# Will this change to a Trainium2 kernel pass its check?

The kernel runs 3 model parts in a row (ditxl, bertb, codegen350) on the 8 cores of one Trainium2 chip. It is written with Tile and Bass and kept as a source tree under src/, which a build step joins into one file. The check builds it, runs it in the instruction-level simulator with the race detector on, and compares the outputs with a reference. The source before the change passes.

## The change

~~~diff
--- a/src/bertb/layer.py
+++ b/src/bertb/layer.py
@@ -10,7 +10,6 @@
 DVE = "S0 S1 S2 T0 S3 T1 S4 T2 S5 T3 X0 T4 T5 X1"
 def run(c):
     loads.vectors(c)
-    loads.following(c)
     qkv.values_sp(c)
     loads.late(c)
     codegen.run(c)
@@ -30,8 +29,9 @@
     proj.pe(c)
     mlp.up_pe(c)
     mlp.down_pe(c)
+    prep.keys_pe(c, range(6))
     mlp.columns_pe(c)
-    prep.keys_pe(c, range(prep.FILLS))
+    prep.keys_pe(c, range(6, prep.FILLS))
     warm(c, 6, c.a["ck"][:, 0, :, :].rearrange("p h f -> p (h f)"), bank=6)
     preload(c, AF.Exp)
     for m in range(6):
--- a/src/bertb/loads.py
+++ b/src/bertb/loads.py
@@ -3,8 +3,8 @@
 from src.bertb.config import MY_T
 from src.bertb.plan import VECTORS
 from src.ditxl.loads import LOADS as BEFORE
-PARTS = {"up": 6, "q": 2, "k": 2, "v": 2, "o": 2, "next_up": 2, "next_down": 2, "down": 6}
-NAMES = [n for w in ("up", "q", "k", "v", "o", *VECTORS, "next_up", "next_down", "down") for n in (names(w, PARTS[w]) if w in PARTS else [w])]
+PARTS = {"up": 6, "q": 2, "k": 2, "v": 2, "o": 2, "down": 6}
+NAMES = [n for w in ("up", "q", "k", "v", "o", *VECTORS, "down") for n in (names(w, PARTS[w]) if w in PARTS else [w])]
 AT = {n: BEFORE + i for i, n in enumerate(NAMES)}
 LOADS = BEFORE + len(NAMES)
 KEYS = dict(zip(VECTORS, ("b_v", "b_o", "g_a", "b_a", "b_down", "g_m", "b_m")))
@@ -20,9 +20,6 @@
 def vectors(c):
     for n in VECTORS:
         issue(c, AT[n], c.a[n][:], c.x[f"bertb_{KEYS[n]}"][:].partition_broadcast(MY_T))
-def following(c):
-    for n in ("up", "down"):
-        issue_parts(c, AT, f"next_{n}", PARTS[f"next_{n}"], c.a[f"cw_{n}"][:], c.x[f"codegen350_w_{n}"][:, :].rearrange("(k p) c -> p k c", p=128))
 def late(c):
     c.sp.wait_ge(c.s.rx_k, PER_SEND)
     issue_parts(c, AT, "down", PARTS["down"], c.a["bw_down"][:], c.x["bertb_w_down"][:, :].rearrange("(k p) c -> p k c", p=128))
--- a/src/codegen350/attn.py
+++ b/src/codegen350/attn.py
@@ -65,7 +65,7 @@
 def back_pe(c):
     a, pe, s = c.a, c.pe, c.s
     pe.wait_ge(s.cs_dve, 4)
-    pe.wait_ge(s.cj_act, 1)
+    pe.wait_ge(s.cj_act, 2)
     for i in range(4):
         last = pe.transpose(back(c)[:, i, :], a["cp"][:, i].rearrange("p j b -> p (j b)"), a["id_b"][0:GROUPS, 0:GROUPS])
     last.then_inc(s.cv_pe, 1)
--- a/src/codegen350/layer.py
+++ b/src/codegen350/layer.py
@@ -17,12 +17,13 @@
     attn.values_pe(c)
     mlp.heads_pe(c)
     mlp.sum_pe(c)
+    qkv.rows(c, range(5, 8), True)
     qkv.act(c)
     mlp.up_act(c)
     preload(c, AF.Exp)
     attn.softmax_act(c)
     mlp.act(c)
-    qkv.rows_dve(c)
+    qkv.rows(c, range(5), False)
     qkv.dve(c)
     attn.softmax_dve(c)
     attn.values_dve(c)
--- a/src/codegen350/loads.py
+++ b/src/codegen350/loads.py
@@ -1,9 +1,9 @@
 from src.bertb.mlp import y_all
 from src.common.exchange import PER_SEND, PER_SHARED
-from src.common.stream import issue
+from src.common.stream import issue, issue_parts, names
 from src.bertb.loads import LOADS as BEFORE
 from src.codegen350.config import B, I, J
-NAMES = ["cos", "sin", "wq", "wk", "wv", "k0", "k1", "k2", "k3", "bd", "o0", "o1", "v0", "v1", "v2", "v3"]
+NAMES = ["cos", "sin", "wq", "wk", "wv", "k0", "k1", "k2", "k3", *names("up", 2), *names("down", 2), "bd", "o0", "o1", "v0", "v1", "v2", "v3"]
 AT = {n: BEFORE + i for i, n in enumerate(NAMES)}
 LOADS = BEFORE + len(NAMES)
 def cache(c, name, out, past):
@@ -18,6 +18,8 @@
     for i, n in enumerate("qkv"):
         issue(c, AT[f"w{n}"], a["cw"][:, i, :, :], x[f"codegen350_w_{n}"][:, :].rearrange("(k p) c -> p k c", p=128))
     cache(c, "k", a["ck"], x["codegen350_k_past"])
+    for n in ("up", "down"):
+        issue_parts(c, AT, n, 2, a[f"cw_{n}"][:], x[f"codegen350_w_{n}"][:, :].rearrange("(k p) c -> p k c", p=128))
     issue(c, AT["bd"], a["cbd"][:], x["codegen350_b_down"][:].partition_broadcast(B))
 def late(c):
     c.sp.wait_ge(c.s.bd_pe, 1)
--- a/src/codegen350/mlp.py
+++ b/src/codegen350/mlp.py
@@ -1,9 +1,8 @@
 from concourse import mybir
 from src.common import exchange
 from src.common.blocks import by_tiles
-from src.common.stream import landed
+from src.common.stream import landed, names
 from src.codegen350.config import B, COL_UP, D, HM, KT
-from src.bertb.loads import parts
 from src.codegen350.loads import AT
 AF, ALU = mybir.ActivationFunctionType, mybir.AluOpType
 WIDE = 512
@@ -11,8 +10,8 @@
 def at(n):
     return slice(WIDE * n, WIDE * n + WIDE)
 def up_pe(c):
-    for i in parts("next_up"):
-        c.pe.wait_ge(*landed(c, i))
+    for n in names("up", 2):
+        c.pe.wait_ge(*landed(c, AT[n]))
     c.pe.wait_ge(c.s.cj_dve, 1)
     outs = [c.a.bank(7)[:, B * m : B * m + B] for m in range(HM)]
     by_tiles(c.nc, outs, lambda m, k: c.a["cw_up"][:, k, 128 * m : 128 * m + 128], lambda m, k: c.a["chT"][:, k, :], KT).then_inc(c.s.cu_pe, 1)
@@ -29,8 +28,8 @@
         last = c.pool.tensor_tensor(c.a["cx"][:, lo:hi], c.a["crows"][:, src : src + hi - lo], c.a["cbd"][:, lo:hi], ALU.add)
     last.then_inc(c.s.cx_pool, 1)
 def down_pe(c):
-    for i in parts("next_down"):
-        c.pe.wait_ge(*landed(c, i))
+    for n in names("down", 2):
+        c.pe.wait_ge(*landed(c, AT[n]))
     c.pe.wait_ge(c.s.cu_act, 1)
     for n in (0, 1):
         for m in range(HM):
@@ -62,7 +61,7 @@
     v.tensor_copy(a["cslice"][:], a.bank(6)[0:B, 0:128]).then_inc(s.cd_dve, 1)
     v.wait_ge(s.cx_pool, 1)
     v.wait_ge(s.rx_sum, exchange.PER_SEND)
-    v.tensor_tensor(a["cy"][:], a["call"][:].rearrange("p r f -> p (r f)"), a["cx"][:], ALU.add).then_inc(s.cd_dve, 1)
+    result(c, v, 0)
 def send_parts(c):
     c.pool.wait_ge(c.s.cd_dve, 1)
     c.pool.wait_ge(c.s.cd_act, 1)
@@ -70,4 +69,10 @@
 def send_slice(c):
     c.pool.wait_ge(c.s.cd_dve, 2)
     exchange.gather(c, c.a["call"][:], c.a["cslice"][:], c.s.rx_sum)
+    c.pool.wait_ge(c.s.cx_pool, 1)
+    c.pool.wait_ge(c.s.rx_sum, exchange.PER_SEND)
+    result(c, c.pool, 1)
+def result(c, engine, n):
+    total = c.a["call"][:].rearrange("p r f -> p (r f)")[:, at(n)]
+    engine.tensor_tensor(c.a["cy"][:, at(n)], total, c.a["cx"][:, at(n)], ALU.add)
 
--- a/src/codegen350/qkv.py
+++ b/src/codegen350/qkv.py
@@ -3,24 +3,30 @@
 from src.common.stream import landed
 from src.codegen350.config import B, COL_B, COL_G, HALF, J, KT, SCALE, XT
 from src.codegen350.loads import AT
-ALU = mybir.AluOpType
+ALU, AF = mybir.AluOpType, mybir.ActivationFunctionType
 def heads(ps):
     return ps[:, 0 : 2 * B].rearrange("p (h b) -> p h b", h=2)
 def by_block(ap):
     return ap.rearrange("p (j i) -> p j i", j=J)
-def rows_dve(c):
-    c.dve.wait_ge(c.s.rx_x3, PER_SEND)
-    for k in range(KT):
+def rows(c, ks, on_act):
+    engine = c.act if on_act else c.dve
+    engine.wait_ge(c.s.rx_x3, PER_SEND)
+    for k in ks:
         at = HALF * (k % XT)
         g, b = (c.a["cols"][:, col + k : col + k + 1] for col in (COL_G, COL_B))
-        last = c.dve.tensor_scalar(c.a["chT"][:, k, :].rearrange("p (r t) -> p r t", r=2), c.a["bxT3_all"][:, 6:8, at : at + HALF], g, b, op0=ALU.mult, op1=ALU.add)
-    last.then_inc(c.s.cj_dve, 1)
+        out, src = c.a["chT"][:, k, :].rearrange("p (r t) -> p r t", r=2), c.a["bxT3_all"][:, 6:8, at : at + HALF]
+        if on_act:
+            last = c.act.activation(out, src, AF.Identity, bias=b, scale=g)
+        else:
+            last = c.dve.tensor_scalar(out, src, g, b, op0=ALU.mult, op1=ALU.add)
+    last.then_inc(c.s.cj_act if on_act else c.s.cj_dve, 1)
 def pe(c):
     a, pe = c.a, c.pe
     pe.wait_ge(*landed(c, AT["wv"]))
     pe.wait_ge(c.s.ct_pool, 2)
     pe.wait_ge(c.s.ct_dve, 1)
     pe.wait_ge(c.s.cj_dve, 1)
+    pe.wait_ge(c.s.cj_act, 1)
     q, kn, vn = heads(a.bank(0)), a.bank(5)[:, 0:B], a.bank(6)[:, 0:B]
     for k in range(KT):
         for out, w, opens in (
--- a/src/ditxl/layer.py
+++ b/src/ditxl/layer.py
@@ -39,6 +39,7 @@
     mod.first_pe(c)
     mod.pack_pe(c)
     ln1.columns_pe(c)
+    qkv.warm_pe(c)
     steps(c, ATTN_PE, {"Q": qkv.pair_pe, "V": qkv.value_pe, "S": attn.scores_pe, "T": attn.turn_pe, "M": mod.second_pe, "X": attn.mix_pe})
     warm(c, 8, c.a["dw_qkv"][:, 0, :, :].rearrange("p w e -> p (w e)"))
     gates.pe(c, (6, 7, 0))
--- a/src/ditxl/qkv.py
+++ b/src/ditxl/qkv.py
@@ -1,4 +1,5 @@
 from concourse import mybir
+from src.common.blocks import warm
 from src.common.stream import landed
 from src.ditxl.config import CHUNK, COL_K, E, KT, MY_E, SCALE
 from src.ditxl.loads import AT
@@ -6,6 +7,11 @@
 PAIRS = (6, 4, 6, 6)
 def ones(c):
     c.pool.memset(c.a["dv"][:, :, :, E : E + 1], 1.0).then_inc(c.s.q_pool, 1)
+def warm_pe(c):
+    c.pe.wait_ge(c.s.m_dve, 3)
+    for n in ("wq", "wk", "wv"):
+        c.pe.wait_ge(*landed(c, AT[n]))
+    warm(c, 8, c.a["dw_qkv"][:, 0, :, :].rearrange("p w e -> p (w e)"))
 def pair_pe(c, n):
     h, which = divmod(n, 2)
     if n == 0:
~~~

## Review

The diff moves the codegen350 feed-forward weight loads behind the key cache, drops a call in src/codegen350/mlp.py and splits the final sum there over two engines. Which waits and signals do up_pe, down_pe, send_slice and sum_pe have in that file, and does it raise cx_pool or cj_act?

~~~text
$ cat -n src/codegen350/mlp.py | sed -n '1,75p'
1	from concourse import mybir
2	from src.common import exchange
3	from src.common.blocks import by_tiles
4	from src.common.stream import landed
5	from src.codegen350.config import B, COL_UP, D, HM, KT
6	from src.bertb.loads import parts
7	from src.codegen350.loads import AT
8	AF, ALU = mybir.ActivationFunctionType, mybir.AluOpType
9	WIDE = 512
10	PARTS = (2, 3)
11	def at(n):
12	    return slice(WIDE * n, WIDE * n + WIDE)
13	def up_pe(c):
14	    for i in parts("next_up"):
15	        c.pe.wait_ge(*landed(c, i))
16	    c.pe.wait_ge(c.s.cj_dve, 1)
17	    outs = [c.a.bank(7)[:, B * m : B * m + B] for m in range(HM)]
18	    by_tiles(c.nc, outs, lambda m, k: c.a["cw_up"][:, k, 128 * m : 128 * m + 128], lambda m, k: c.a["chT"][:, k, :], KT).then_inc(c.s.cu_pe, 1)
19	def up_act(c):
20	    c.act.wait_ge(c.s.cu_pe, 1)
21	    for m in range(HM):
22	        bias = c.a["cols"][:, COL_UP + m : COL_UP + m + 1]
23	        last = c.act.activation(c.a["chidT"][:, m, :], c.a.bank(7)[:, B * m : B * m + B], AF.Gelu_apprx_tanh, bias=bias)
24	    last.then_inc(c.s.cu_act, 1)
25	def rows_pool(c):
26	    c.pool.wait_ge(c.s.cx_in, 16)
27	    c.pool.wait_ge(*landed(c, AT["bd"]))
28	    for lo, hi, src in ((0, 768, 0), (768, 1024, 0)):
29	        last = c.pool.tensor_tensor(c.a["cx"][:, lo:hi], c.a["crows"][:, src : src + hi - lo], c.a["cbd"][:, lo:hi], ALU.add)
30	    last.then_inc(c.s.cx_pool, 1)
31	def down_pe(c):
32	    for i in parts("next_down"):
33	        c.pe.wait_ge(*landed(c, i))
34	    c.pe.wait_ge(c.s.cu_act, 1)
35	    for n in (0, 1):
36	        for m in range(HM):
37	            c.pe.matmul(c.a.bank(PARTS[n])[0:B, :], c.a["chidT"][:, m, :], c.a["cw_down"][:, m, at(n)], start=m == 0, stop=False)
38	def heads_pe(c):
39	    for n in ("o0", "o1"):
40	        c.pe.wait_ge(*landed(c, AT[n]))
41	    c.pe.wait_ge(c.s.cv_dve, 3)
42	    for n in (0, 1):
43	        for h in (0, 1):
44	            last = c.pe.matmul(c.a.bank(PARTS[n])[0:B, :], c.a["cmixT"][:, h, :], c.a["cw_o"][:, h, at(n)], start=False, stop=h == 1)
45	        last.then_inc(c.s.cd_pe, 1)
46	def sum_pe(c):
47	    c.pe.wait_ge(c.s.rx_part, exchange.PER_SEND)
48	    ps = c.a.bank(6)[0:B, 0:128]
49	    for r in range(8):
50	        last = c.pe.matmul(ps, c.a["id_b"][0:B, 0:B], c.a["crecv"][:, r, :], start=r == 0, stop=r == 7)
51	    last.then_inc(c.s.cd_pe, 1)
52	def half(c, n):
53	    return c.a["cpart"][:, 4 * n : 4 * n + 4, :].rearrange("p s f -> p (s f)"), c.a.bank(PARTS[n])[0:B, :]
54	def act(c):
55	    c.act.wait_ge(c.s.cd_pe, 2)
56	    c.act.copy(*half(c, 1)).then_inc(c.s.cd_act, 1)
57	def dve(c):
58	    a, v, s = c.a, c.dve, c.s
59	    v.wait_ge(s.cd_pe, 1)
60	    v.tensor_copy(*half(c, 0)).then_inc(s.cd_dve, 1)
61	    v.wait_ge(s.cd_pe, 3)
62	    v.tensor_copy(a["cslice"][:], a.bank(6)[0:B, 0:128]).then_inc(s.cd_dve, 1)
63	    v.wait_ge(s.cx_pool, 1)
64	    v.wait_ge(s.rx_sum, exchange.PER_SEND)
65	    v.tensor_tensor(a["cy"][:], a["call"][:].rearrange("p r f -> p (r f)"), a["cx"][:], ALU.add).then_inc(s.cd_dve, 1)
66	def send_parts(c):
67	    c.pool.wait_ge(c.s.cd_dve, 1)
68	    c.pool.wait_ge(c.s.cd_act, 1)
69	    exchange.all_to_all(c, c.a["crecv"][:], c.a["cpart"][:], c.s.rx_part)
70	def send_slice(c):
71	    c.pool.wait_ge(c.s.cd_dve, 2)
72	    exchange.gather(c, c.a["call"][:], c.a["cslice"][:], c.s.rx_sum)
~~~

mlp.py shows that line 65 raises cd_dve a third time, that up_pe waits for cj_dve but not cj_act, and that rows_pool raises cx_pool; it shows no signal of cj_act. The new result raises nothing. Which lines of src/ wait for or raise cd_dve, cj_act, cj_dve and cx_in, and which touch cy, cx, crows and call?

~~~text
$ grep -rnE 'cd_dve|cj_act|cj_dve|cx_in|cx_pool|"cy"|"cx"|"crows"|"call"|rx_sum|rx_x3|cy\b' src
src/schedule.py:26:    nc.sync.dma_start(out=outs[2][:, :], in_=a["cy"][:])
src/bertb/mlp.py:65:    exchange.gather(c, a["bxT3_all"][:], a["bxT3"][:], s.rx_x3)
src/bertb/mlp.py:66:    g.wait_ge(s.rx_x3, exchange.PER_SEND)
src/codegen350/mlp.py:16:    c.pe.wait_ge(c.s.cj_dve, 1)
src/codegen350/mlp.py:26:    c.pool.wait_ge(c.s.cx_in, 16)
src/codegen350/mlp.py:29:        last = c.pool.tensor_tensor(c.a["cx"][:, lo:hi], c.a["crows"][:, src : src + hi - lo], c.a["cbd"][:, lo:hi], ALU.add)
src/codegen350/mlp.py:30:    last.then_inc(c.s.cx_pool, 1)
src/codegen350/mlp.py:60:    v.tensor_copy(*half(c, 0)).then_inc(s.cd_dve, 1)
src/codegen350/mlp.py:62:    v.tensor_copy(a["cslice"][:], a.bank(6)[0:B, 0:128]).then_inc(s.cd_dve, 1)
src/codegen350/mlp.py:63:    v.wait_ge(s.cx_pool, 1)
src/codegen350/mlp.py:64:    v.wait_ge(s.rx_sum, exchange.PER_SEND)
src/codegen350/mlp.py:65:    v.tensor_tensor(a["cy"][:], a["call"][:].rearrange("p r f -> p (r f)"), a["cx"][:], ALU.add).then_inc(s.cd_dve, 1)
src/codegen350/mlp.py:67:    c.pool.wait_ge(c.s.cd_dve, 1)
src/codegen350/mlp.py:71:    c.pool.wait_ge(c.s.cd_dve, 2)
src/codegen350/mlp.py:72:    exchange.gather(c, c.a["call"][:], c.a["cslice"][:], c.s.rx_sum)
src/codegen350/attn.py:18:    pe.wait_ge(c.s.cj_dve, 2)
src/codegen350/attn.py:23:    pe.wait_ge(c.s.cj_dve, 3)
src/codegen350/attn.py:68:    pe.wait_ge(s.cj_act, 1)
src/codegen350/plan.py:7:    "r4": [[("bxT3_stays", (128, 2304), BF), ("crows", (B, 768), BF), ("cbd", (B, D), BF)]],
src/codegen350/plan.py:16:        ("crecv", (B, 8, 128), BF), ("cslice", (B, 128), F32), ("call", (B, 8, 128), F32), 
src/codegen350/plan.py:17:        ("cx", (B, D), F32), ("cy", (B, D), BF),
src/codegen350/loads.py:24:    c.sp.wait_ge(c.s.rx_x3, PER_SEND)
src/codegen350/loads.py:31:    c.sp.dma_start(out=c.a["crows"][:], in_=y_all(c)[288:384, :]).then_inc(c.s.cx_in, 16)
src/codegen350/qkv.py:12:    c.dve.wait_ge(c.s.rx_x3, PER_SEND)
src/codegen350/qkv.py:17:    last.then_inc(c.s.cj_dve, 1)
src/codegen350/qkv.py:23:    pe.wait_ge(c.s.cj_dve, 1)
src/codegen350/qkv.py:42:    last.then_inc(c.s.cj_dve, 1)
src/codegen350/qkv.py:47:    last.then_inc(c.s.cj_dve, 1)
src/codegen350/qkv.py:50:    c.act.copy(c.a["cvn"][:], c.a.bank(6)[:, 0:B]).then_inc(c.s.cj_act, 1)
~~~

The diff also changes src/codegen350/layer.py, where rows is now called once on the activation engine and once on the vector engine. In which order do the engines, the tensor engine among them, run the parts of codegen350?

~~~text
$ cat -n src/codegen350/layer.py | sed -n '1,60p'
1	from concourse import mybir
2	from src.codegen350 import attn, loads, mlp, qkv
3	from src.common.blocks import preload
4	AF = mybir.ActivationFunctionType
5	SENDS = 17
6	def run(c):
7	    loads.rows(c)
8	    mlp.send_parts(c)
9	    mlp.rows_pool(c)
10	    mlp.send_slice(c)
11	    c.pool.wait_ge(c.s.tx, SENDS * c.pool.remote_dma_broadcast_local_sem_inc)
12	    qkv.pe(c)
13	    mlp.up_pe(c)
14	    attn.scores_pe(c)
15	    mlp.down_pe(c)
16	    attn.back_pe(c)
17	    attn.values_pe(c)
18	    mlp.heads_pe(c)
19	    mlp.sum_pe(c)
20	    qkv.act(c)
21	    mlp.up_act(c)
22	    preload(c, AF.Exp)
23	    attn.softmax_act(c)
24	    mlp.act(c)
25	    qkv.rows_dve(c)
26	    qkv.dve(c)
27	    attn.softmax_dve(c)
28	    attn.values_dve(c)
29	    mlp.dve(c)
~~~

The two results show the only then_inc on the final sum at mlp.py line 65, no wait for cd_dve 3 in src/, and cy being read at src/schedule.py line 26; layer.py runs qkv.pe before up_pe. The dropped increment and the new pool half of cy remain open. What orders line 26 after both halves?

~~~text
$ cat -n src/schedule.py | sed -n '1,40p'
1	from src.bertb import layer as bertb
2	from src.bertb.plan import PLAN as BERTB
3	from src.codegen350 import layer as codegen350
4	from src.codegen350.plan import PLAN as CODEGEN350
5	from src.common import consts
6	from src.common.arena import Arena
7	from src.common.exchange import PER_SHARED
8	from src.common.order import Ctx, section
9	from src.ditxl import layer as ditxl
10	from src.ditxl.plan import PLAN as DITXL
11	def program(tc, ins, outs):
12	    nc = tc.nc
13	    a = Arena(nc, [consts.PLAN, DITXL, BERTB, CODEGEN350])
14	    c = Ctx(tc, a, ins)
15	    with section(c, "ditxl"):
16	        ditxl.run(c)
17	    late = [(c.s.rx_y, PER_SHARED, "dy_dram"), (c.s.rx_y1, PER_SHARED, "by_dram")]
18	    with section(c, "bertb", late=late):
19	        bertb.run(c)
20	    y, by_owner = outs[0], a.made["dy_dram"][:, :].rearrange("(r h i) d -> h r i d", r=8, h=2)
21	    for half, lo in ((0, 384), (1, 0)):
22	        nc.sync.dma_start(out=y[lo : lo + 384, :].rearrange("(r i) d -> r i d", i=48), in_=by_owner[half])
23	    with section(c, "codegen350"):
24	        codegen350.run(c)
25	    nc.sync.dma_start(out=outs[1][:, :], in_=a.made["by_dram"][:, :])
26	    nc.sync.dma_start(out=outs[2][:, :], in_=a["cy"][:])
~~~

The grep gives src/codegen350/plan.py lines 7 to 17 for crows, cbd, call and cy. The moved weight loads write cw_up and cw_down, and the earlier write of chT may now meet another tile. In which regions are cw_up, cw_down, chT and ck placed?

~~~text
$ cat -n src/codegen350/plan.py | sed -n '1,50p'
1	from src.codegen350.config import B, D, GROUPS, HM, I, J, KT, TURNED
2	from src.common.arena import BF, F32
3	PLAN = {
4	    "r1": [[("ckT", (128, TURNED, 128), BF), ("crot", (128, 4, 32, 16), F32), ("cwq2", (128, 2, KT, 128), BF)]],
5	    "r2": [[("ck", (128, I, 2, 256), BF)]],
6	    "r3": [[("cw", (128, 3, KT, 128), BF), ("ccos", (128, 16), BF), ("csin", (128, 16), BF)]],
7	    "r4": [[("bxT3_stays", (128, 2304), BF), ("crows", (B, 768), BF), ("cbd", (B, D), BF)]],
8	    "r5": [[("cw_up", (128, KT, 512), BF), ("cw_down", (128, HM, D), BF), ("cw_o", (128, 2, D), BF)]],
9	    "r6": [[("cv", (128, I, 2, 256), BF)]],
10	    "act": [[
11	        ("chT", (128, KT, B), BF), 
12	        ("cqb", (128, 2, J, I, 2), BF), ("cprod", (128, J, 2, I), F32), ("cs", (128, GROUPS, 4), F32),
13	        ("cnmax", (GROUPS, J), F32), ("cnew", (GROUPS, J), F32), ("csum", (GROUPS, J), F32), ("crinv", (GROUPS, J), F32),
14	        ("cp", (GROUPS, 4, J, 32), BF), ("cpb", (128, 2, 2, J, GROUPS), BF), ("cnew_rows", (GROUPS, J, I), F32),
15	        ("cnew_v", (128, B), F32), ("cvn", (128, B), F32), ("cmixT", (128, 2, B), BF), ("chidT", (128, HM, B), BF), ("cpart", (B, 8, 128), BF),
16	        ("crecv", (B, 8, 128), BF), ("cslice", (B, 128), F32), ("call", (B, 8, 128), F32), 
17	        ("cx", (B, D), F32), ("cy", (B, D), BF),
18	    ]],
19	}
~~~

The earlier grep lists the signals of cj_dve but not the callers of the loads. The load order on the sync queue decides whether landed counts still match and whether writes start too early. Where are landed, issue, issue_parts and names defined?

~~~text
$ grep -rnE 'def |LOADS|next_up|next_down|keys_pe|FILLS|\bparts\b|cw_up|cw_down|loads\.(early|late|rows|following|vectors)|codegen\.|chT' src/common/stream.py
1:def landed(c, i):
3:def issue(c, i, out, src):
8:def names(name, n):
10:def issue_parts(c, at, name, n, out, src):
~~~

The question of memory and of load order also needs the use of these names in all files. Which lines of src/ name cw_up, cw_down, chT, next_up, next_down, parts, FILLS, following, keys_pe or the late loads?

~~~text
$ grep -rnE 'next_up|next_down|cw_up|cw_down|"cw_|"chT"|parts\(|FILLS|following|keys_pe|loads\.|BEFORE|m_dve|"r[0-9]+"' src
src/ditxl/gates.py:5:    c.dve.tensor_copy(c.a["dmod_b"][:], c.a["dmod"][:]).then_inc(c.s.m_dve, 1)
src/ditxl/gates.py:7:    c.pe.wait_ge(c.s.m_dve, 7)
src/ditxl/layer.py:14:    loads.first(c)
src/ditxl/layer.py:75:    steps(c, MLP, {"D": lambda c, i: mlp.down_out(c, i, 0), "U": mlp.sum_dve})
src/ditxl/mlp.py:88:def sum_dve(c, i):
src/ditxl/plan.py:4:    "r1": [[("dw_mod", (128, 6 * D), BF), ("dw_mod16", (16, 6 * D), BF)]],
src/ditxl/plan.py:5:    "r2": [[("dx", (128, 6, D), BF), ("dhT", (128, KT, T), BF)]],
src/ditxl/plan.py:6:    "r3": [[("dw_qkv", (128, KT, 3, MY_E), BF)]],
src/ditxl/plan.py:7:    "r4": [[("dw_o", (128, KT, D), BF)], [("drecv", (MY_T, 8, D), BF)]],
src/ditxl/plan.py:8:    "r5": [[("dw_up", (128, KT, HID), BF), ("dw_down", (128, 5, D), BF)]],
src/ditxl/plan.py:9:    "r6": [
src/ditxl/mod.py:23:    last.then_inc(c.s.m_dve, 1)
src/ditxl/mod.py:32:    c.pe.wait_ge(c.s.m_dve, 1)
src/ditxl/mod.py:43:    c.dve.tensor_copy(c.a["dmod_part"][:, 0:18], c.a.bank(0)[:, 0:18]).then_inc(c.s.m_dve, 1)
src/ditxl/mod.py:45:    c.pool.wait_ge(c.s.m_dve, 2)
src/ditxl/mod.py:56:    c.dve.tensor_scalar(c.a["dbq"][:], cols[0:72, COL_Q : COL_Q + 2], SCALE, None, op0=ALU.mult).then_inc(c.s.m_dve, 1)
src/ditxl/mod.py:62:    v.tensor_tensor(a["dmod"][:, lo:hi], a["dmod"][:, lo:hi], a["cols"][:, COL_MOD + lo : COL_MOD + hi], ALU.add).then_inc(c.s.m_dve, 1)
src/ditxl/mod.py:70:    c.dve.tensor_copy(c.a["dmod_part"][:, 18:54], c.a.bank(7)[:, 18:54]).then_inc(c.s.m_dve, 1)
src/ditxl/mod.py:72:    c.pool.wait_ge(c.s.m_dve, 5)
src/ditxl/loads.py:43:    issue_parts(c, AT, "wo", 3, a["dw_o"][:], x["ditxl_w_o"][:, :].rearrange("(k p) c -> p k c", p=128))
src/ditxl/loads.py:49:    issue_parts(c, AT, "w_up", 3, a["dw_up"][:], x["ditxl_w_up"][:, :].rearrange("(k p) c -> p k c", p=128))
src/ditxl/loads.py:51:    issue_parts(c, AT, "w_down", 2, a["dw_down"][:, 0:4, :], wd[0:512, :].rearrange("(k p) c -> p k c", p=128))
src/ditxl/qkv.py:28:        c.act.wait_ge(c.s.m_dve, 3)
src/ditxl/qkv.py:41:        c.pe.wait_ge(c.s.m_dve, 5)
src/ditxl/ln1.py:10:FILLS = KT
src/ditxl/ln1.py:27:    for f in range(FILLS):
src/ditxl/ln1.py:40:    engine.wait_ge(c.s.m_dve, 4)
src/common/arena.py:6:SIZES = {"const": 8192, "r1": 36864, "r2": 27648, "r3": 9216, "r4": 20736, "r5": 21888, "r6": 36864, "act": 30720, "kt": 20480}
src/common/stream.py:10:def issue_parts(c, at, name, n, out, src):
src/bertb/proj.py:22:        c.pe.wait_ge(s.bm_dve, half + 1)
src/bertb/proj.py:25:    for i in parts("o"):
src/bertb/proj.py:30:    for i in parts("up"):
src/bertb/layer.py:12:    loads.vectors(c)
src/bertb/layer.py:13:    loads.following(c)
src/bertb/layer.py:15:    loads.late(c)
src/bertb/layer.py:34:    prep.keys_pe(c, range(prep.FILLS))
src/bertb/mlp.py:13:    for i in parts("up"):
src/bertb/mlp.py:31:    for i in parts("down"):
src/bertb/attn.py:51:    c.dve.tensor_tensor(out, ps[:, :, 0:E], r.unsqueeze(2).to_broadcast([MY_T, 6, E]), ALU.mult).then_inc(c.s.bm_dve, 1)
src/bertb/plan.py:5:    "r1": [[("bw_up", (128, KT, HM * 128), BF)]],
(84 lines in all)
~~~

schedule.py line 26 has no wait of its own and stands after the codegen350 section closes on line 24, so the order of cy depends on that close; plan.py puts cw_up and cw_down in r5 and chT first in act. Still open: cy, chT over earlier act tiles, load order. Around the hunks in src/bertb/layer.py, what order do the engines and loads have?

~~~text
$ cat -n src/bertb/layer.py | sed -n '1,60p'
1	from concourse import mybir
2	from src.common.blocks import preload, warm
3	from src.common.order import steps
4	from src.bertb import attn, loads, mlp, proj, qkv
5	from src.codegen350 import loads as codegen, prep
6	from src.ditxl import mlp as ditxl
7	AF = mybir.ActivationFunctionType
8	SENDS = 15
9	PE = "S0 S1 S2 S3 T0 S4 T1 S5 T2 X0 T3 T4 T5 X1"
10	DVE = "S0 S1 S2 T0 S3 T1 S4 T2 S5 T3 X0 T4 T5 X1"
11	def run(c):
12	    loads.vectors(c)
13	    loads.following(c)
14	    qkv.values_sp(c)
15	    loads.late(c)
16	    codegen.run(c)
17	    codegen.late(c)
18	    qkv.pool(c)
19	    ditxl.y_send(c)
20	    qkv.residual(c)
21	    proj.pool(c)
22	    prep.turn(c, c.pool, 0, c.s.ct_pool)
23	    prep.twice(c)
24	    mlp.pool(c)
25	    c.pool.wait_ge(c.s.tx, SENDS * c.pool.remote_dma_broadcast_local_sem_inc)
26	    prep.clear(c)
27	    qkv.pe(c)
28	    warm(c, 8, c.a["bw_qkv"][:, 0, 0, 0:512])
29	    steps(c, PE, {"S": attn.scores_pe, "T": attn.turn_pe, "X": attn.mix_pe})
30	    proj.pe(c)
31	    mlp.up_pe(c)
32	    mlp.down_pe(c)
33	    mlp.columns_pe(c)
34	    prep.keys_pe(c, range(prep.FILLS))
35	    warm(c, 6, c.a["ck"][:, 0, :, :].rearrange("p h f -> p (h f)"), bank=6)
36	    preload(c, AF.Exp)
37	    for m in range(6):
38	        attn.exp_act(c, m)
39	    preload(c, AF.Gelu_apprx_tanh)
40	    mlp.up_act(c)
41	    prep.keys_out(c, (0, 1, 2, 3, 4, 5, 6, 8, 10))
42	    qkv.dve(c)
43	    steps(c, DVE, {"S": attn.max_dve, "T": attn.turn_dve, "X": attn.mix_dve})
44	    proj.dve(c)
45	    mlp.up_dve(c)
46	    prep.turn(c, c.dve, 1, c.s.ct_dve)
47	    mlp.dve(c)
48	    prep.keys_out(c, prep.ON_DVE)
~~~

The layer file has one keys_pe call on line 34, after columns_pe on line 33, and the diff splits it around columns_pe, while keys_out(ON_DVE) follows mlp.dve on the vector engine and fills 0 to 6, 8 and 10 are drained after mlp.up_act. A bank overwrite or a cycle through mlp.dve is possible. In src/codegen350/prep.py, which banks and waits do fills 0 to 5 have?

~~~text
$ cat -n src/codegen350/prep.py | sed -n '1,70p'
1	from concourse import mybir
2	from src.common.blocks import transposes
3	from src.common.stream import landed
4	from src.codegen350.config import I, J, TURNED
5	from src.codegen350.loads import AT
6	ALU = mybir.AluOpType
7	FILLS = TURNED // 8
8	BANKS = (1, 2, 3, 4)
9	ON_DVE = (7, 9, 11)
10	def turn(c, engine, which, sem):
11	    a = c.a
12	    for n in ("cos", "sin", "wk" if which else "wq"):
13	        engine.wait_ge(*landed(c, AT[n]))
14	    engine.wait_ge(c.s.bu_pe, 3)
15	    w = a["cw"][:, which].rearrange("p k (h e) -> p (k h) e", h=2)[:, :, 0:32].rearrange("p n (i two) -> p n i two", two=2)
16	    even, odd = w[:, :, :, 0], w[:, :, :, 1]
17	    cos, sin = (a[t][:].unsqueeze(1).to_broadcast([128, 16, 16]) for t in ("ccos", "csin"))
18	    t = a["crot"][:, :, 16 * which : 16 * which + 16]
19	    for i, (x, y) in enumerate(((even, cos), (odd, sin), (odd, cos), (even, sin))):
20	        engine.tensor_tensor(t[:, i], x, y, ALU.mult)
21	    engine.drain()
22	    engine.tensor_tensor(even, t[:, 0], t[:, 1], ALU.subtract)
23	    engine.tensor_tensor(odd, t[:, 2], t[:, 3], ALU.add).then_inc(sem, 1)
24	def twice(c):
25	    c.pool.drain()
26	    for h in (0, 1):
27	        for s in (0, 1):
28	            last = c.pool.tensor_copy(c.a["cwq2"][:, h, :, 64 * s : 64 * s + 64], c.a["cw"][:, 0, :, 64 * h : 64 * h + 64])
29	    last.then_inc(c.s.ct_pool, 1)
30	def clear(c):
31	    for t in ("cqb", "cpb", "cprod"):
32	        last = c.pool.memset(c.a[t][:], 0.0)
33	    last.then_inc(c.s.ct_pool, 1)
34	def done_with(c, n):
35	    return (c.s.ck_dve, ON_DVE.index(n) + 1) if n in ON_DVE else (c.s.ck_act, n + 1 - sum(m < n for m in ON_DVE))
36	def keys_pe(c, fills):
37	    for n in fills:
38	        if n == 0:
39	            for j in range(J):
40	                c.pe.wait_ge(*landed(c, AT[f"k{j}"]))
41	            c.pe.wait_ge(c.s.bu_act, 3)
42	        if n >= 4:
43	            c.pe.wait_ge(*done_with(c, n - 4))
44	        units = [divmod(u, 2) for u in range(8 * n, 8 * n + 8)]
45	        ins = [c.a["ck"][:, g % I, g // I, 128 * pair : 128 * pair + 128] for g, pair in units]
46	        transposes(c.nc, c.a.bank16(BANKS[n % 4]), ins, c.a["id_b"]).then_inc(c.s.ck_pe, 1)
47	def keys_out(c, fills):
48	    for n in fills:
49	        on_dve = n in ON_DVE
50	        (c.dve if on_dve else c.act).wait_ge(c.s.ck_pe, n + 1)
51	        out = c.a["ckT"][:, 8 * n : 8 * n + 8, :].rearrange("p g s -> p (g s)")
52	        (c.dve.tensor_copy if on_dve else c.act.copy)(out, c.a.bank16(BANKS[n % 4])).then_inc(c.s.ck_dve if on_dve else c.s.ck_act, 1)
~~~

prep.py lines 8 to 46 show fills 0 to 5 writing banks 1 to 4, waiting at fill 0 for k0 to k3 and bu_act 3, and from fill 4 for the drain four fills earlier, which is on the activation engine. So fills 4 and 5 wait for no drain behind mlp.dve. Which banks of src/bertb/mlp.py are still unread when down_pe ends?

~~~text
$ cat -n src/bertb/mlp.py | sed -n '1,80p'
1	from concourse import mybir
2	from src.common import exchange, norms
3	from src.common.arena import BF
4	from src.common.blocks import by_tiles, transposes
5	from src.common.stream import landed
6	from src.bertb import proj
7	from src.bertb.config import D, EPS, HM, KT, MY_T, T
8	from src.bertb.loads import AT, parts
9	ALU, AF = mybir.AluOpType, mybir.ActivationFunctionType
10	WIDE = 8 * MY_T
11	OUT = ((6, slice(0, MY_T)), (7, slice(64, 64 + MY_T)))
12	def up_pe(c):
13	    for i in parts("up"):
14	        c.pe.wait_ge(*landed(c, i))
15	    c.pe.wait_ge(c.s.bp_dve, 5)
16	    for i in range(3):
17	        outs = [c.a.bank(3 + i)[:, MY_T * m : MY_T * m + MY_T] for m in range(8)]
18	        w = lambda m, k: c.a["bw_up"][:, k, 128 * (8 * i + m) : 128 * (8 * i + m) + 128]
19	        by_tiles(c.nc, outs, w, lambda m, k: c.a["bx1T"][:, MY_T * k : MY_T * k + MY_T], KT).then_inc(c.s.bu_pe, 1)
20	def up_dve(c):
21	    for i in range(3):
22	        c.dve.wait_ge(c.s.bu_pe, i + 1)
23	        bias = c.a["cols2"][:, 8 * i : 8 * i + 8].unsqueeze(2).to_broadcast([128, 8, MY_T])
24	        ps = c.a.bank(3 + i)[:, 0:WIDE]
25	        c.dve.tensor_tensor(ps.rearrange("p (m t) -> p m t", m=8), ps.rearrange("p (m t) -> p m t", m=8), bias, ALU.add).then_inc(c.s.bu_dve, 1)
26	def up_act(c):
27	    for i in range(3):
28	        c.act.wait_ge(c.s.bu_dve, i + 1)
29	        c.act.activation(c.a["bhidT"][:, WIDE * i : WIDE * i + WIDE], c.a.bank(3 + i)[:, 0:WIDE], AF.Gelu_apprx_tanh).then_inc(c.s.bu_act, 1)
30	def down_pe(c):
31	    for i in parts("down"):
32	        c.pe.wait_ge(*landed(c, i))
33	    c.pe.wait_ge(c.s.bu_act, 3)
34	    lhsTs = [c.a["bhidT"][:, MY_T * m : MY_T * m + MY_T] for m in range(HM)]
35	    proj.two_chunks(c, lhsTs, [c.a["bw_down"][:, m, :] for m in range(HM)], OUT).then_inc(c.s.bd_pe, 1)
36	def columns_pe(c):
37	    c.pe.wait_ge(c.s.bd_dve, 4)
38	    ins = [c.a["bxn"][:, 128 * k : 128 * k + 128] for k in range(KT)]
39	    transposes(c.nc, c.a.bank16(0)[:, 0 : KT * MY_T], ins, c.a["id_b"]).then_inc(c.s.bd_pe, 1)
40	def dve(c):
41	    a, s, v = c.a, c.s, c.dve
42	    v.wait_ge(s.bd_pe, 1)
43	    v.wait_ge(s.b_pool, 4)
44	    proj.add_rows(c, OUT, s.bd_dve, 1)
45	    for n in ("bgm", "bbm"):
46	        v.wait_ge(*landed(c, AT[n]))
47	    v.drain()
48	    v.scalar_tensor_tensor(a["bt"][:], a["bx1"][:], a["bmv"][:, 0:1], a["bgm"][:], op0=ALU.subtract, op1=ALU.mult)
49	    v.wait_ge(s.b_pool, 5)
50	    v.drain()
51	    v.scalar_tensor_tensor(a["by"][:], a["bt"][:], a["brstd"][:], a["bbm"][:], op0=ALU.mult, op1=ALU.add).then_inc(s.bd_dve, 1)
52	    v.drain()
53	    norms.stats(c.nc, a["by"][:], 256, a["bst"][:], a["bmv"][:], again=(0,)).then_inc(s.bd_dve, 1)
54	    v.wait_ge(s.b_pool, 6)
55	    norms.shift_scale(c.nc, a["bxn"][:], a["by"][:], a["bmv"][:, 0:1], a["brstd"][:]).then_inc(s.bd_dve, 1)
56	    v.wait_ge(s.bd_pe, 2)
57	    v.tensor_copy(a["bxT3"][:], a.bank16(0)[:, 0 : KT * MY_T]).then_inc(s.bd_dve, 1)
58	def pool(c):
59	    a, s, g = c.a, c.s, c.pool
60	    g.wait_ge(s.bd_dve, 1)
61	    norms.rstd(c, a["brstd"][:], a["bmv"][:, 1:2], EPS).then_inc(s.b_pool, 1)
62	    g.wait_ge(s.bd_dve, 3)
63	    norms.rstd(c, a["brstd"][:], a["bmv"][:, 1:2], EPS).then_inc(s.b_pool, 1)
64	    g.wait_ge(s.bd_dve, 5)
65	    exchange.gather(c, a["bxT3_all"][:], a["bxT3"][:], s.rx_x3)
66	    g.wait_ge(s.rx_x3, exchange.PER_SEND)
67	    exchange.gather_rows(c, y_all(c)[:, :], a["by"][:], s.rx_y1)
68	def y_all(c):
69	    return c.a.dram("by_dram", (T, D), BF)
~~~

bertb/mlp.py line 11 gives down_pe banks 6 and 7, and line 39 gives columns_pe bank 0, so fills 0 to 5 in banks 1 to 4 miss both; fill 0 waits for bu_act 3, past the reads of banks 3 to 5. Still open: the sync queue ahead of k0 to k3, the section close for cy, and the bank of the added warm. Which lines in src/ state them?

~~~text
$ grep -rnE 'sp\.wait_ge|def warm|def landed|def section|barrier|yield|tile_critical|[^a-z]late\b.*:|return \(?c\.s|bank=|BANKS =|release|\bguard|snap' src
src/ditxl/loads.py:24:    c.sp.wait_ge(c.s.const, 1)
src/ditxl/ln1.py:9:BANKS = (2, 3, 4, 5, 6, 7)
src/schedule.py:18:    with section(c, "bertb", late=late):
src/common/stream.py:1:def landed(c, i):
src/common/stream.py:6:        c.sp.wait_ge(c.ring[i % r], 16 * (i // r))
src/common/order.py:7:def section(c, name, late=()):
src/common/order.py:10:    with c.tc.tile_critical(name=name, done=done):
src/common/order.py:11:        yield
src/common/order.py:14:        late = {n: (sem, count) for sem, count, n in late}
src/common/order.py:15:        used = [t[:] for n, t in c.a.used.items() if n not in late] + [c.a.psum[:]]
src/common/order.py:18:        for n, key in late.items():
src/common/blocks.py:19:def warm(c, n, rhs, bank=0):
src/bertb/proj.py:32:    warm(c, 12, a["bw_up"][:, 0, 0:512], bank=2)
src/bertb/layer.py:35:    warm(c, 6, c.a["ck"][:, 0, :, :].rearrange("p h f -> p (h f)"), bank=6)
src/bertb/loads.py:13:    c.sp.wait_ge(c.s.m_pe, 3)
src/bertb/loads.py:15:    c.sp.wait_ge(c.s.q_pe, 10)
src/bertb/loads.py:16:    c.sp.wait_ge(c.s.rx_h2c, PER_SEND)
src/bertb/loads.py:26:def late(c):
src/bertb/loads.py:27:    c.sp.wait_ge(c.s.rx_k, PER_SEND)
src/bertb/qkv.py:74:    c.sp.wait_ge(c.s.rx_v, exchange.PER_SHARED)
src/codegen350/loads.py:15:    c.sp.wait_ge(s.bp_pe, 3)
src/codegen350/loads.py:22:def late(c):
src/codegen350/loads.py:23:    c.sp.wait_ge(c.s.bd_pe, 1)
src/codegen350/loads.py:24:    c.sp.wait_ge(c.s.rx_x3, PER_SEND)
src/codegen350/loads.py:30:    c.sp.wait_ge(c.s.rx_y1, PER_SHARED)
src/codegen350/prep.py:8:BANKS = (1, 2, 3, 4)
src/codegen350/prep.py:35:    return (c.s.ck_dve, ON_DVE.index(n) + 1) if n in ON_DVE else (c.s.ck_act, n + 1 - sum(m < n for m in ON_DVE))
~~~

The grep gives warm bank 0 by default, k0 to k3 behind bp_pe 3, not bd_pe 2, and ring waits by issue index; order.py lines 10 to 18 wrap a section in tile_critical with a done argument, whose contents stay unread. The added warm waits for m_dve 3. In src/ditxl/mod.py, what does bank 0 hold before that, and can m_dve reach 3 without later tensor work?

~~~text
$ cat -n src/ditxl/mod.py | sed -n '16,76p'
16	    c.dve.wait_ge(c.s.m_act, 2)
17	    for p, i in PARTS:
18	        t = c.a["dtanh"][p, i]
19	        c.dve.tensor_scalar(t, t, 1.0, 0.5, op0=ALU.add, op1=ALU.mult)
20	    c.dve.drain()
21	    for p, i in PARTS:
22	        last = c.dve.tensor_tensor(c.a["dsilu"][p, i], c.a["dtanh"][p, i], c.a["dcond"][p, i], ALU.mult)
23	    last.then_inc(c.s.m_dve, 1)
24	def part(c, lo, hi, bank):
25	    ps, a = c.a.bank(bank), c.a
26	    for w, (p, i) in zip(("dw_mod", "dw_mod16"), PARTS):
27	        for m in range(lo, hi):
28	            first, end = i.start == 0 and m == lo, i.start == 1
29	            last = c.pe.matmul(ps[:, m : m + 1], a[w][:, 128 * m : 128 * m + 128], a["dsilu"][p, i], start=first, stop=end, skip_group_check=True)
30	    last.then_inc(c.s.m_pe, 1)
31	def first_pe(c):
32	    c.pe.wait_ge(c.s.m_dve, 1)
33	    c.pe.wait_ge(*landed(c, AT["mod"]))
34	    c.pe.wait_ge(*landed(c, AT["mod16"]))
35	    part(c, 0, 18, 0)
36	def pack_pe(c):
37	    for n in ROWS:
38	        c.pe.wait_ge(*landed(c, AT[n]))
39	    c.pe.wait_ge(c.s.const, 2)
40	    transposes(c.nc, c.a.bank16(1)[:, 0:152], [c.a["rows"][:], c.a["rows2"][:]], c.a["id_b"]).then_inc(c.s.m_pe, 1)
41	def first_dve(c):
42	    c.dve.wait_ge(c.s.m_pe, 1)
43	    c.dve.tensor_copy(c.a["dmod_part"][:, 0:18], c.a.bank(0)[:, 0:18]).then_inc(c.s.m_dve, 1)
44	def first_send(c):
45	    c.pool.wait_ge(c.s.m_dve, 2)
46	    exchange.gather(c, c.a["dmod_all"][:], c.a["dmod_part"][:, 0:18], c.s.rx_mod)
47	def pack_dve(c):
48	    cols = c.a["cols"]
49	    c.dve.wait_ge(c.s.m_pe, 2)
50	    c.dve.tensor_copy(cols[:], c.a.bank16(1)[:, 0:128])
51	    c.dve.tensor_copy(c.a["cols2"][:], c.a.bank16(1)[:, 128:152])
52	    c.dve.drain()
53	    c.dve.tensor_scalar(cols[:, BERT_Q : BERT_Q + 6], cols[:, BERT_Q : BERT_Q + 6], BERT_SCALE, None, op0=ALU.mult)
54	    for at in (COL_MOD + 9, COL_MOD + 36):
55	        c.dve.tensor_scalar(cols[:, at : at + 9], cols[:, at : at + 9], 1.0, None, op0=ALU.add)
56	    c.dve.tensor_scalar(c.a["dbq"][:], cols[0:72, COL_Q : COL_Q + 2], SCALE, None, op0=ALU.mult).then_inc(c.s.m_dve, 1)
57	def total(c, lo, hi, name, rx):
58	    a, v = c.a, c.dve
59	    v.wait_ge(rx, exchange.PER_SEND)
60	    v.tensor_reduce(a["dmod"][:, lo:hi], a[name][:].rearrange("p r m -> p m r"), X.X, ALU.add)
61	    v.drain()
62	    v.tensor_tensor(a["dmod"][:, lo:hi], a["dmod"][:, lo:hi], a["cols"][:, COL_MOD + lo : COL_MOD + hi], ALU.add).then_inc(c.s.m_dve, 1)
63	def second_pe(c):
64	    c.pe.wait_ge(*landed(c, AT["mod_b"]))
65	    c.pe.wait_ge(*landed(c, AT["mod16_b"]))
66	    c.pe.wait_ge(c.s.q_dve, 4)
67	    part(c, 18, 54, 7)
68	def second_dve(c):
69	    c.dve.wait_ge(c.s.m_pe, 3)
70	    c.dve.tensor_copy(c.a["dmod_part"][:, 18:54], c.a.bank(7)[:, 18:54]).then_inc(c.s.m_dve, 1)
71	def second_send(c):
72	    c.pool.wait_ge(c.s.m_dve, 5)
73	    exchange.gather(c, c.a["dmod_all2"][:], c.a["dmod_part"][:, 18:54], c.s.rx_mod2)
~~~

By mod.py lines 43 and 56, bank 0 is copied out at m_dve 2, before the same engine raises 3, and 3 needs m_pe 2 from pack_pe ahead of the warm. Left open: the section close in order.py, the landing order of dw_qkv, earlier users of the chT bytes. Does the changed kernel pass the check?

## Verdict

1. Weight loads for cw_up and cw_down move behind k0 to k3. Names and issues move together, so the ring rule (stream.py line 6) keeps its order; up_pe and down_pe wait on the new indices. k0 to k3 stand behind bp_pe 3 (codegen350/loads.py line 15), not behind columns_pe.
2. Fills 0 to 5 now precede columns_pe. They use banks 1 to 4 (prep.py line 8). The unread output of down_pe is in banks 6 and 7, columns_pe uses bank 0 (bertb/mlp.py lines 11 and 39), and bu_act 3 follows the reads of banks 3 to 5. Fills 4 and 5 wait for ck_act 1 and 2, raised after up_act, so no cycle runs through mlp.dve.
3. chT is split over two engines. qkv.pe waits for cj_dve 1 and cj_act 1 and precedes up_pe; the cvn copy makes cj_act 2, which back_pe now awaits. Both increments come from one engine in order.
4. cy is split into disjoint halves, each behind cx_pool and rx_sum. Nothing in src/ awaited cd_dve 3. The output copy stands after the section, whose close likely covers both engines; order.py was not opened, so this is the weightiest open risk.
5. The added warm writes bank 0 after m_dve 3, past the copy at mod.py line 43; line 56 needs only earlier tensor work. The landing of dw_qkv is likely independent of it.
6. Earlier users of the chT bytes are open, likely closed by the section. Outcome: passes.

Forecast: passes.

## The check

~~~text
tile_stack_ditxl_bertb_codegen350.py: 37 modules, 1656 lines
Relative error of output 0 in the simulator: 2.482e-03
Relative error of output 1 in the simulator: 4.499e-03
Relative error of output 2 in the simulator: 6.048e-03
1 passed
~~~

## What the pass rests on

The check passed with relative errors of 2.482e-03, 4.499e-03 and 6.048e-03, which shows no reason for the pass. The split of chT rests on the new wait for cj_act in qkv.pe, beside waits for the landing of wv, ct_pool, ct_dve and cj_dve. Does the race detector report chT once that one wait is gone?

The wait for cj_act 1 in qkv.pe guards the tensor engine's read of chT rows 5 to 7, which the activation engine now writes. The remaining waits there name cj_dve, ct_pool, ct_dve and the landing of wv, and cj_dve 1 covers only the vector engine's rows 0 to 4. Without the wait no printed line orders the activation writes before the matmuls, so the run should end with a race between the activation engine's write and the tensor engine's read of chT.

~~~diff
--- a/src/codegen350/qkv.py
+++ b/src/codegen350/qkv.py
@@ -26,7 +26,6 @@
     pe.wait_ge(c.s.ct_pool, 2)
     pe.wait_ge(c.s.ct_dve, 1)
     pe.wait_ge(c.s.cj_dve, 1)
-    pe.wait_ge(c.s.cj_act, 1)
     q, kn, vn = heads(a.bank(0)), a.bank(5)[:, 0:B], a.bank(6)[:, 0:B]
     for k in range(KT):
         for out, w, opens in (
~~~

Data race: the detector should raise a RaceCondition on chT between the activation engine's write of row 5 and a matmul read in qkv.pe; the build itself should succeed.

~~~text
tile_stack_ditxl_bertb_codegen350.py: 37 modules, 1655 lines
E   concourse.bass_interp.WorkerRaceCondition: Worker process crashed during simulation: 1 (exit code 1), 2 (exit code 1), 3 (exit code 1), 4 (exit code 1), 5 (exit code 1), 6 (exit code 1), 7 (exit code 1), 8 (exit code 1)
E   Worker 1 raised bass_rust.RaceCondition: Single-core race (core 0)
E   READ(timed_kernel/chT_2589) without proper synchronization with prior op WRITE(timed_kernel/chT_2589) which is Activation instruction #87, but this READ is only synchronized with Activation instructions through #86.
E   Prior Instruction I-2908 : ACT Activation wait:S[k_end_bertb_pe]>=1 out=[dt.bfloat16@timed_kernel/chT_2589_set+480:[[768, 128], [1, 96]]] in=[dt.bfloat16@timed_kernel/bxT3_all_1804_set+1968:[[2304, 128], [288, 2], [1, 48]], dt.float32@timed_kernel/cols_1374_set+100:[[128, 128], [1, 1]], dt.float32@timed_kernel/cols_1374_set+92:[[128, 128], [1, 1]], 0] func=ActivationFunctionType.Identity  layer=timed_kernel
E   Current Instruction I-2610 :  PE Matmult out=[dt.float32@psum_set:[[4096, 128], [1, 96]]] in=[dt.bfloat16@timed_kernel/chT_2589_set+480:[[768, 128], [1, 96]], dt.bfloat16@timed_kernel/cwq2_1790_set+640:[[2048, 128], [1, 128]]] start_tensor_calc=False stop_tensor_calc=False tile_size=(128, 128) tile_position=(0, 0)  layer=timed_kernel
E   Prior WRITE AP: PhysicalAccessPattern(ap=[[768, 128], [1, 96]], offset=480, dtype=dt.bfloat16, dynamic_ap_info=None, memref='timed_kernel/chT_2589', memsetref='timed_kernel/chT_2589_set', shape_register=None, bass_ap=None)
E   Current READ AP: PhysicalAccessPattern(ap=[[768, 128], [1, 96]], offset=480, dtype=dt.bfloat16, dynamic_ap_info=None, memref='timed_kernel/chT_2589', memsetref='timed_kernel/chT_2589_set', shape_register=None, bass_ap=None)
E   Shadow view of prior WRITE:1893
E   Shadow view of current READ:1893
E   Prior Instruction Traceback:
E     File "test_sim_stack_ditxl_bertb_codegen350.py", line 1161, in test_tile_stack_ditxl_bertb_codegen350
E       _rtest()
E     File "test_sim_stack_ditxl_bertb_codegen350.py", line 867, in test_tile_stack_ditxl_bertb_codegen350
E       _ret = tile_stack_ditxl_bertb_codegen350_kernel(tc, ins, outs)
E     File "src/main.py:7, in tile_stack_ditxl_bertb_codegen350_kernel
E       schedule__program(tc, ins, outs)
E     File "src/schedule.py:24, in schedule__program
E       codegen350_layer__run(c)
E     File "src/codegen350/layer.py:20, in codegen350_layer__run
E       codegen350_qkv__rows(c, range(5, 8), True)
E     File "src/codegen350/qkv.py:19, in codegen350_qkv__rows
E       last = c.act.activation(out, src, codegen350_qkv__AF.Identity, bias=b, scale=g)
E   Current Instruction Traceback:
E     File "test_sim_stack_ditxl_bertb_codegen350.py", line 1161, in test_tile_stack_ditxl_bertb_codegen350
E       _rtest()
E     File "test_sim_stack_ditxl_bertb_codegen350.py", line 867, in test_tile_stack_ditxl_bertb_codegen350
E       _ret = tile_stack_ditxl_bertb_codegen350_kernel(tc, ins, outs)
E     File "src/main.py:7, in tile_stack_ditxl_bertb_codegen350_kernel
E       schedule__program(tc, ins, outs)
E     File "src/schedule.py:24, in schedule__program
E       codegen350_layer__run(c)
E     File "src/codegen350/layer.py:12, in codegen350_layer__run
E       codegen350_qkv__pe(c)
E     File "src/codegen350/qkv.py:37, in codegen350_qkv__pe
E       last = pe.matmul(out, w, a["chT"][:, k, :], start=opens and k == 0, stop=k == codegen350_config__KT - 1, skip_group_check=True)
E   caused by RuntimeError: in instruction I-2610: OpDebugInfo(OpDebugInfoData { op_name: None, tensorizer_id: None, filename: Some("tile_stack_ditxl_bertb_codegen350.py"), lineno: Some(1095), bass_funcname: Some("codegen350_qkv__pe"), kernel_name: Some("test_tile_stack_ditxl_bertb_codegen350:timed_kernel"), 
E   (The other workers' errors are in this exception's `raised`, and on stderr.)
1 failed
~~~

## Why

The changed kernel has the activation engine write chT for k 5 to 7 and the vector engine for k 0 to 4; they raise cj_act and cj_dve, and qkv.pe waits for both before its matmuls read chT. The changed kernel passed; with the wait for cj_act 1 removed from qkv.pe, worker 1 raised RaceCondition between the activation write and a matmul read of chT. The runs do not isolate the moved loads, the early fills, the split of cy, the added warm or the count of 2 in back_pe. In the source before the change and in the changed kernel, which both passed, qkv.pe waited for a signal from each engine that wrote chT; the run that lacked one of these waits failed.

Read before the verdict: src/codegen350/mlp.py:1-75, src/codegen350/layer.py:1-60, src/schedule.py:1-40, src/codegen350/plan.py:1-50, src/bertb/layer.py:1-60, src/codegen350/prep.py:1-70, src/bertb/mlp.py:1-80, src/ditxl/mod.py:16-76.
